# Will this change to a Trainium2 kernel pass its check?

The kernel runs 3 model parts in a row (internlm, longf, tinymoe) on the 8 cores of one Trainium2 chip. It is written with Tile and Bass and kept as a source tree under src/, which a build step joins into one file. The check builds it, runs it in the instruction-level simulator with the race detector on, and compares the outputs with a reference. The source before the change passes.

## The change

~~~diff
--- a/src/common/arena.py
+++ b/src/common/arena.py
@@ -1,23 +1,23 @@
 from src.common.types import BF, F32
 CONST = 16512
-R1 = CONST + 2624
+R1 = CONST + 2880
 R2 = R1 + 43904
-R4 = R2 + 26656
+R4 = R2 + 41248
 A = R4 + 10336
 PIECE = 12288
 B = A + 3 * PIECE
 C = B + 37888
-assert C + 52992 <= 229344
-SLOTS = [*(B + n * PIECE for n in range(3)), *(C + n * PIECE for n in range(4)), *(A + n * PIECE for n in range(3))]
+assert C + 3 * PIECE <= 229344
+SLOTS = [zone + n * PIECE for zone in (A, B, C) for n in range(3)]
 BANKS = {
-    0: "x transposed (chunks 0..7); internlm output, blocks 0..2 and 6, 7; y0 of tile 0 turned back; longf output; expert sum",
+    0: "x transposed (chunks 0..7); internlm output, blocks 0..2 and 6, 7; y0 of tile 0 turned back; longf output and down; expert sum",
     1: "x transposed (chunks 8..15); q/k transposed of tiles 3, 4; weights of unit 9; internlm output, blocks 3..5; y0 turned back; longf down; expert sum",
     2: "q/k/v, even tiles; scores of unit 9; longf k of tiles 2, 0; weights of odd longf units; longf up; expert sum",
     3: "q/k/v, odd tiles; scores of unit 9; longf q/v of tiles 2, 0; mix of odd longf units; longf up; gate, even",
     4: "q/k transposed of tiles 0..2, weights of a unit transposed; x1 transposed; up, even",
     5: "scores, even units (unit 8 takes 5 and 6); longf k of tile 1; longf up; gate, odd",
-    6: "scores, odd units; longf q/v of tile 1; norms; up, odd",
-    7: "mix of a unit; gates and selected rows of the expert layer",
+    6: "scores, odd units; longf q/v of tile 1; norms; longf down; up, odd",
+    7: "mix of a unit; gates of the expert layer; longf down; selected rows",
 }
 class Places:
     def __init__(self, tensors):
--- a/src/common/consts.py
+++ b/src/common/consts.py
@@ -6,9 +6,9 @@
     "ident": (CONST, (128, 128), BF), "ones": (CONST + 256, (128, 128), BF), "causal": (CONST + 512, (128, 128), BF),
     "near": (CONST + 768, (128, 128), BF), "far": (CONST + 1024, (128, 128), BF), "zero": (CONST + 1280, (128, 128), BF),
     "pair": (CONST + 1536, (128, 128), F32), "pick": (CONST + 2048, (128, 64), BF), "place": (CONST + 2176, (128, 192), BF),
-    "eps6": (CONST + 2560, (128, 1), F32), "eps5": (CONST + 2592, (128, 1), F32),
+    "eps6": (CONST + 2560, (128, 1), F32), "eps5": (CONST + 2592, (128, 1), F32), "quarter": (CONST + 2624, (128, 128), BF),
 }
-EPS, IDENT, CAUSAL, PAIR, RANKED = 4, 6, 7, 11, 17
+EPS, IDENT, CAUSAL, PAIR, RANKED = 4, 7, 8, 12, 18
 def pool(k):
     g, t, con = k.nc.gpsimd, k.t, k.s.con
     g.memset(t.ones, 1.0).then_inc(con, 1)
@@ -16,12 +16,13 @@
     g.memset(t.eps6, 1e-6).then_inc(con, 1)
     g.memset(t.eps5, 1e-5).then_inc(con, 1)
     g.memset(t.pair, 0.0).then_inc(con, 1)
-    g.wait_ge(con, 5)
+    g.memset(t.quarter, 0.25).then_inc(con, 1)
+    g.wait_ge(con, 6)
     g.affine_select(t.ident, t.ones, [[-1, 128]], ALU.is_equal, 0.0, base=0, channel_multiplier=1).then_inc(con, 1)
     g.affine_select(t.causal, t.zero, [[-1, 128]], ALU.is_ge, NEG, base=0, channel_multiplier=1).then_inc(con, 1)
     g.affine_select(t.pick, t.ones[:, 0:64], [[-2, 64]], ALU.is_equal, 0.0, base=-1, channel_multiplier=1).then_inc(con, 1)
     for n, off in enumerate((0, 64, -64)):
-        g.wait_ge(con, 8 + n)
+        g.wait_ge(con, 9 + n)
         g.affine_select(t.pair, t.pair, [[-1, 128]], ALU.not_equal, 0.5, base=off, channel_multiplier=1).then_inc(con, 1)
     for arm in g.switch_core_id(n=IDS):
         me, way = rank(arm), 1 if rank(arm) < 4 else -1
--- a/src/common/layernorm.py
+++ b/src/common/layernorm.py
@@ -8,7 +8,7 @@
     k.nc.tensor.wait_ge(k.s.st, 4 * r + 2)
     k.nc.tensor.matmul(paired(k), k.t.pair, k.t.mv, start=True, stop=True).then_inc(k.s.pr, 1)
 def paired(k):
-    return k.bank[6][:, 0:2]
+    return k.bank[4][:, 384:386]
 def spread_dve(k, r):
     dve, t, st = k.nc.vector, k.t, k.s.st
     dve.wait_ge(k.s.pr, r + 1)
--- a/src/common/stream.py
+++ b/src/common/stream.py
@@ -1,4 +1,4 @@
-RING, BIG, PARTS = 8, 4, 4
+RING, BIG, PARTS = 16, 4, 3
 def semaphores(tc):
     return [tc.alloc_semaphore(f"ring{n}") for n in range(RING)], [tc.alloc_semaphore(f"big{n}") for n in range(BIG)]
 def small(nc, ring, first, loads):
--- a/src/internlm/plan.py
+++ b/src/internlm/plan.py
@@ -38,7 +38,7 @@
     nc, src = k.nc, k.ins["internlm_w_o"].rearrange("(c p) n -> p c n", p=128)
     for arm in nc.sync.switch_core_id(n=IDS):
         for j in BIG_O:
-            for lo, to, n in columns_of(rank(arm)):
-                for c in (4 * j, 4 * j + 2):
-                    nc.sync.dma_start(k.t.wo[:, c : c + 2, to : to + n], src[:, c : c + 2, lo : lo + n]).then_inc(k.big[j % stream.BIG], 16)
+            (lo, to, n), (lo2, to2, n2) = columns_of(rank(arm))
+            for a, b, m in ((lo, to, n), (lo2, to2, n2 // 2), (lo2 + n2 // 2, to2 + n2 // 2, n2 // 2)):
+                nc.sync.dma_start(k.t.wo[:, 4 * j : 4 * j + 4, b : b + m], src[:, 4 * j : 4 * j + 4, a : a + m]).then_inc(k.big[j % stream.BIG], 16)
 
--- a/src/longf/attend.py
+++ b/src/longf/attend.py
@@ -21,14 +21,14 @@
     softmax.weigh_dve(k, u, where(u)[2])
 def turn_pe(k, u):
     softmax.turn_pe(k, u, where(u)[2], k.bank16[4 - 2 * (u % 2)], [(k.s.te, u - 1)])
-def turned_dve(k, u):
-    softmax.turned(k, u, where(u)[2], k.bank16[4 - 2 * (u % 2)], k.nc.vector)
+def turned_act(k, u):
+    softmax.turned(k, u, where(u)[2], k.bank16[4 - 2 * (u % 2)], k.nc.scalar)
 def mix_bank(k, u):
     return k.bank[7 - 4 * (u % 2)][0:64, 0:128]
 def mix_pe(k, u):
     t, h, n = where(u)
     softmax.mix_pe(k, u, mix_bank(k, u), [k.t.vv[:, j, 64 * h : 64 * h + 64] for j in range(n // 128)], [(k.s.me, max(u - 1, FIRST_UNIT))])
-def mixed_act(k, u):
+def mixed_dve(k, u):
     t, h, n = where(u)
-    softmax.mixed(k, u, mix_bank(k, u), k.t.lmix[:, h, 128 * t : 128 * t + 128], k.nc.scalar)
+    softmax.mixed(k, u, mix_bank(k, u), k.t.lmix[:, h, 128 * t : 128 * t + 128], k.nc.vector)
 
--- a/src/longf/config.py
+++ b/src/longf/config.py
@@ -1,7 +1,8 @@
 from src.internlm.config import LOADS as BEFORE
 WIDTH, HEADS, HEAD = 768, 3, 64
 CHUNKS = 6
-HIDDEN = 24
+HIDDEN = 6
+MATES = 4
 HALF = 384
 OWNERS = 2
 FIRST_UNIT = 10
@@ -9,7 +10,7 @@
 SCALE = 0.125
 LOCAL_TILE = ({1: 0, 2: 1, 3: 2}, {4: 0, 3: 1, 2: 2})
 LOCAL_TOKEN = (0, 64, 128, 192, 128, 192, 0, 64)
-LOAD_QK, LOAD_V, LOAD_BQK, LOAD_BV, LOAD_BO, LOAD_VEC, LOAD_BUP, LOAD_BDOWN = (BEFORE + n for n in (3, 4, 8, 9, 10, 18, 21, 22))
-LOADS = 23
-BIG_O, BIG_UP, BIG_DOWN, BIGS = 4, (5, 6, 7), (8, 9, 10), 11
+LOAD_QK, LOAD_V, LOAD_BQK, LOAD_BV, LOAD_BO, LOAD_VEC, LOAD_BUP, LOAD_BDOWN = (BEFORE + n for n in (3, 4, 8, 9, 10, 18, 19, 20))
+LOADS = 21
+BIG_O, BIG_UP, BIG_DOWN, BIGS = 4, 5, 6, 7
 
--- a/src/longf/finish.py
+++ b/src/longf/finish.py
@@ -1,8 +1,7 @@
 from src.common import layernorm
 from src.common.exchange import send, signal
 from src.common.routes import CORES, EIGHT, IDS, SIXTEEN, order, rank, to_any
-from src.common.types import ALU
-from src.longf.config import HALF, HEADS
+from src.longf.config import HEADS, MATES
 def clear_pool(k):
     g, s = k.nc.gpsimd, k.s
     g.memset(k.t.y1, 0.0).then_inc(s.zy1, 1)
@@ -14,10 +13,7 @@
     layernorm.pair_pe(k, 1)
 def dve(k):
     dve, t, s = k.nc.vector, k.t, k.s
-    dve.wait_ge(s.xf, 1)
-    dve.wait_ge(s.dn, 1)
-    dve.tensor_tensor(t.x1, k.bank[1][:, 0:HALF], t.x1, ALU.add).then_inc(s.zz, 1)
-    dve.wait_ge(s.zz, 1)
+    dve.wait_ge(s.zz, 3)
     layernorm.stats_dve(k, 1, t.x1)
     layernorm.spread_dve(k, 1)
     layernorm.centre_dve(k, t.x1, t.vec[:, 2])
@@ -33,6 +29,7 @@
 def arrived_pool(k):
     g = k.nc.gpsimd
     g.wait_ge(k.s.x3s, SIXTEEN * 4 * HEADS)
+    g.wait_ge(k.s.x4s, SIXTEEN * 3 * MATES)
     g.wait_ge(k.s.y1s, EIGHT)
     for arm in g.switch_core_id(n=IDS):
         if rank(arm) == 0:
--- a/src/longf/mlp.py
+++ b/src/longf/mlp.py
@@ -1,6 +1,8 @@
+from src.common.exchange import send
+from src.common.routes import IDS, SIXTEEN, order, rank, to_near
 from src.common.stream import BIG, PARTS, RING
 from src.common.types import ACT
-from src.longf.config import BIG_DOWN, BIG_UP, CHUNKS, FIRST_UNIT, HALF, HIDDEN, LOAD_BDOWN, LOAD_BUP, UNITS
+from src.longf.config import BIG_DOWN, BIG_UP, CHUNKS, FIRST_UNIT, HALF, HIDDEN, LOAD_BDOWN, LOAD_BUP, MATES, UNITS
 ROWS = (2, 3, 5)
 def turn_pe(k):
     pe, s = k.nc.tensor, k.s
@@ -12,37 +14,50 @@
 def turned_dve(k):
     k.nc.vector.wait_ge(k.s.xt, 1)
     k.nc.vector.tensor_copy(k.t.x1T.rearrange("p c h t -> p (c h t)"), k.bank16[4][:, 0:HALF]).then_inc(k.s.xv, 1)
+def share_pool(k):
+    g, t, s = k.nc.gpsimd, k.t, k.s
+    g.wait_ge(s.xv, 1)
+    for arm in g.switch_core_id(n=IDS):
+        me = rank(arm)
+        for peer in order(me)[::2]:
+            send(g, to_near(arm, peer), t.xg[:, me % MATES].rearrange("p c h t -> p (c h t)"), t.x1T.rearrange("p c h t -> p (c h t)"), s.x4r, s.x4s)
 def up_pe(k, q):
     pe, t, s, acc = k.nc.tensor, k.t, k.s, k.bank[ROWS[q]]
     if q == 0:
-        for j in range(LOAD_BUP - 2, LOAD_BUP + 1):
-            pe.wait_ge(k.ring[j % RING], 16 * (j // RING + 1))
+        pe.wait_ge(k.ring[LOAD_BUP % RING], 16 * (LOAD_BUP // RING + 1))
+        pe.wait_ge(k.big[BIG_UP % BIG], 16 * PARTS * (BIG_UP // BIG + 1))
         pe.wait_ge(s.me, FIRST_UNIT + UNITS)
-        pe.wait_ge(s.xv, 1)
-    pe.wait_ge(k.big[BIG_UP[q] % BIG], 16 * PARTS * (BIG_UP[q] // BIG + 1))
-    for f in range(8):
-        pe.matmul(acc[:, 64 * f : 64 * f + 64], t.rows[32 * q : 32 * q + 1, 128 * f : 128 * f + 128], t.ones[32 * q : 32 * q + 1, 0:64], start=f == 0, stop=False, skip_group_check=True)
-    for f in range(8):
-        lo = 128 * (8 * q + f)
+    for f in range(2):
+        lo = 128 * (2 * q + f)
+        ones = t.ones[0:1, :].unsqueeze(1).to_broadcast([1, 2, 128])
+        pe.matmul(acc[:, 256 * f : 256 * f + 256], t.rows[0:1, lo : lo + 128], ones, start=f == 0, stop=False, skip_group_check=True)
+    if q == 0:
+        pe.wait_ge(s.x4r, SIXTEEN * MATES)
+    for f in range(2):
+        lo = 128 * (2 * q + f)
         for c in range(CHUNKS):
-            last = pe.matmul(acc[:, 64 * f : 64 * f + 64], t.wu[:, c, lo : lo + 128], t.x1T[:, c % 3, c // 3], start=False, stop=c == CHUNKS - 1, skip_group_check=True)
+            last = pe.matmul(acc[:, 256 * f : 256 * f + 256], t.wu[:, c, lo : lo + 128], t.xg[:, :, c % 3, c // 3], start=False, stop=c == CHUNKS - 1, skip_group_check=True)
     last.then_inc(s.up, 1)
 def gelu_act(k, q):
     k.nc.scalar.wait_ge(k.s.up, q + 1)
-    k.nc.scalar.activation(k.t.hid[:, 8 * q : 8 * q + 8], k.bank[ROWS[q]].rearrange("p (f t) -> p f t", f=8), ACT.Gelu_apprx_tanh).then_inc(k.s.ge, 1)
-def down_pe(k, q):
-    pe, t, s = k.nc.tensor, k.t, k.s
-    y = [k.bank[1][64 * h : 64 * h + 64, 0:HALF] for h in range(2)]
+    k.nc.scalar.activation(k.t.hid[:, 2 * q : 2 * q + 2].rearrange("p f t -> p (f t)"), k.bank[ROWS[q]], ACT.Gelu_apprx_tanh).then_inc(k.s.ge, 1)
+def output_of(k, tile):
+    return k.every[:, 6 * tile : 6 * tile + 2].rearrange("p b n -> p (b n)")[:, 0:768]
+def down_pe(k, tile, q):
+    pe, t, s, y = k.nc.tensor, k.t, k.s, output_of(k, tile)
+    parts = ((0, 512), (512, 768))
     if q == 0:
-        pe.wait_ge(s.nv, 2)
-        pe.wait_ge(k.ring[LOAD_BDOWN % RING], 16 * (LOAD_BDOWN // RING + 1))
-        for h in range(2):
-            pe.matmul(y[h], t.ones[32:33, 0:64], t.rows[32:33, 1024 + HALF * h : 1024 + HALF * h + HALF], start=True, stop=False, skip_group_check=True)
-    pe.wait_ge(k.big[BIG_DOWN[q] % BIG], 16 * PARTS * (BIG_DOWN[q] // BIG + 1))
+        if tile == 0:
+            pe.wait_ge(s.nv, 2)
+            pe.wait_ge(s.gp, 4)
+            pe.wait_ge(k.ring[LOAD_BDOWN % RING], 16 * (LOAD_BDOWN // RING + 1))
+            pe.wait_ge(k.big[BIG_DOWN % BIG], 16 * PARTS * (BIG_DOWN // BIG + 1))
+        for lo, hi in parts:
+            pe.matmul(y[:, lo:hi], t.quarter[32:33, :], t.rows[32:33, lo:hi], start=True, stop=False, skip_group_check=True)
     pe.wait_ge(s.ge, q + 1)
-    for f in range(8 * q, 8 * q + 8):
-        for h in range(2):
-            last = pe.matmul(y[h], t.hid[:, f], t.wd[:, f, HALF * h : HALF * h + HALF], start=False, stop=f == HIDDEN - 1, skip_group_check=True)
+    for f in (2 * q, 2 * q + 1):
+        for lo, hi in parts:
+            last = pe.matmul(y[:, lo:hi], t.hid[:, f, 128 * tile : 128 * tile + 128], t.wd[:, f, lo:hi], start=False, stop=f == HIDDEN - 1, skip_group_check=True)
     if q == 2:
         last.then_inc(s.dn, 1)
 
--- a/src/longf/output.py
+++ b/src/longf/output.py
@@ -12,7 +12,7 @@
     pe.wait_ge(s.x2o, EIGHT * 3 * OWNERS)
     y = [k.bank[0][64 * h : 64 * h + 64, 0:HALF] for h in range(2)]
     for h in range(2):
-        pe.matmul(y[h], t.ones[0:1, 0:64], t.rows[0:1, 1024 + HALF * h : 1024 + HALF * h + HALF], start=True, stop=False, skip_group_check=True)
+        pe.matmul(y[h], t.ones[0:1, 0:64], t.rows[0:1, 768 + HALF * h : 768 + HALF * h + HALF], start=True, stop=False, skip_group_check=True)
     for c in range(3):
         for h in range(2):
             pe.matmul(y[h][:, 128 * c : 128 * c + 128], t.lown[:, h, c], t.ident, start=False, stop=False, skip_group_check=True)
@@ -31,7 +31,8 @@
     layernorm.spread_dve(k, 0)
     layernorm.centre_dve(k, y, t.vec[:, 0])
     layernorm.scale_dve(k, 0, 1, t.x1b, t.vec[:, 1]).then_inc(s.xb, 1)
-    layernorm.scale_dve(k, 0, 1, t.x1, t.vec[:, 1]).then_inc(s.xf, 1)
+def rest_dve(k):
+    layernorm.scale_dve(k, 0, 1, k.t.x1, k.t.vec[:, 1]).then_inc(k.s.xf, 1)
 def act(k):
     layernorm.deviation_act(k, 0)
 
--- /dev/null
+++ b/src/longf/parts.py
@@ -0,0 +1,30 @@
+from src.common.exchange import send
+from src.common.routes import IDS, SIXTEEN, order, rank, to_near
+from src.common.types import ALU
+from src.longf.config import HALF, MATES
+from src.longf.mlp import output_of
+def copy_dve(k):
+    k.nc.vector.wait_ge(k.s.dn, 1)
+    k.nc.vector.tensor_copy(k.t.part2[:, 0], output_of(k, 0)).then_inc(k.s.dc, 1)
+def copy_act(k):
+    k.nc.scalar.wait_ge(k.s.dn, 2)
+    k.nc.scalar.copy(k.t.part2[:, 1], output_of(k, 1)).then_inc(k.s.dd, 1)
+def pool(k, tile):
+    g, t, s = k.nc.gpsimd, k.t, k.s
+    g.wait_ge(s.dd if tile else s.dc, 1)
+    for arm in g.switch_core_id(n=IDS):
+        me = rank(arm)
+        for peer in order(me)[::2]:
+            rows = slice(64 * (peer % 2), 64 * (peer % 2) + 64)
+            for h in range(2 if peer % MATES // 2 == tile else 0):
+                send(g, to_near(arm, peer), t.got2[64 * h : 64 * h + 64, me % MATES], t.part2[rows, tile, HALF * h : HALF * h + HALF], s.x4b, s.x4s)
+def add_dve(k):
+    dve, t, zz = k.nc.vector, k.t, k.s.zz
+    dve.wait_ge(k.s.x4b, SIXTEEN * 2 * MATES)
+    dve.tensor_tensor(t.got2[:, 0:2], t.got2[:, 0:2], t.got2[:, 2:4], ALU.add).then_inc(zz, 1)
+    dve.wait_ge(k.s.xf, 1)
+    dve.wait_ge(zz, 1)
+    dve.tensor_tensor(t.x1, t.x1, t.got2[:, 0], ALU.add).then_inc(zz, 1)
+    dve.wait_ge(zz, 2)
+    dve.tensor_tensor(t.x1, t.x1, t.got2[:, 1], ALU.add).then_inc(zz, 1)
+
--- a/src/longf/plan.py
+++ b/src/longf/plan.py
@@ -1,22 +1,23 @@
 from src.common import stream
-from src.common.arena import A, C, R1, R2
+from src.common.arena import C, R1, R2
 from src.common.types import BF, F32
-from src.internlm.config import LOADS as BEFORE, TILES
+from src.internlm.config import LOADS as BEFORE
 from src.longf.config import BIG_O, HALF
 PLACES = {
     "q": (R2, (128, 2, 256), BF), "kk": (R2 + 1024, (128, 2, 384), BF), "vv": (R2 + 2560, (128, 3, 192), BF),
     "lx": (R2 + 3712, (128, 3, 2, 3, 128), BF), "lown": (R2 + 8320, (128, 2, 3, 64), BF), "lmix": (R2 + 9088, (64, 3, 256), BF),
     "mixo": (R2 + 10624, (128, 6, 64), BF), "tmp": (R2 + 11392, (128, 384), F32), "x1": (R2 + 12928, (128, 384), F32),
-    "x1b": (R2 + 14464, (128, 384), BF), "x1T": (R2 + 15232, (128, 3, 2, 64), BF), "hid": (R2 + 16000, (128, 24, 64), BF),
-    "y1b": (R2 + 19072, (128, 384), BF), "rows": (R2 + 19840, (128, 1792), BF), "vec": (R2 + 23424, (128, 4, 384), BF),
-    "bqk": (R2 + 26496, (128, 4), BF), "bqf": (R2 + 26528, (128, 4), F32), "bn": (R2 + 26560, (128, 6), F32), "mv": (R2 + 26592, (128, 2), F32),
-    "ln": (R2 + 26624, (128, 8), F32),
-    "wqk": (C, (128, 6, 384), BF), "wv2": (C + 4608, (128, 6, 192), BF), "wo2": (C + 6912, (128, 6, 768), BF), "wu": (C + 16128, (128, 6, 3072), BF),
-    "wd": (A, (128, 24, 768), BF), "y1": (R1 + 1664, (128, 8, 384), BF),
+    "x1b": (R2 + 14464, (128, 384), BF), "x1T": (R2 + 15232, (128, 3, 2, 64), BF), "xg": (R2 + 16000, (128, 4, 3, 2, 64), BF), "hid": (R2 + 19072, (128, 6, 256), BF),
+    "part2": (R2 + 22144, (128, 2, 768), F32), "got2": (R2 + 28288, (128, 4, 384), F32),
+    "y1b": (R2 + 34432, (128, 384), BF), "rows": (R2 + 35200, (128, 1536), BF), "vec": (R2 + 38016 + 256, (128, 4, 384), BF),
+    "bqk": (R2 + 41088 + 256, (128, 4), BF), "bqf": (R2 + 41376, (128, 4), F32), "bn": (R2 + 41408, (128, 6), F32), "mv": (R2 + 41440, (128, 2), F32),
+    "ln": (R2 + 41472, (128, 8), F32),
+    "wqk": (C, (128, 6, 384), BF), "wv2": (C + 4608, (128, 6, 192), BF), "wo2": (C + 6912, (128, 6, 768), BF),
+    "wu": (C + 16128, (128, 6, 768), BF), "wd": (C + 25344, (128, 6, 768), BF), "y1": (R1 + 1664, (128, 8, 384), BF),
 }
-LOCAL = "bb lk lq ld la lo st pr rs ct xb xf xt xv up ge dn zz yb zy1".split()
-REMOTE = ["x2r0", "x2r1", "x2r2", "x2o", "x3r", "y1c", "y1r"]
-SENT = ["x2s", "x3s", "y1cs", "y1s"]
+LOCAL = "bb lk lq ld la lo st pr rs ct xb xf xt xv up ge dn dc dd zz yb zy1".split()
+REMOTE = ["x2r0", "x2r1", "x2r2", "x2o", "x3r", "x4r", "x4b", "y1c", "y1r"]
+SENT = ["x2s", "x3s", "x4s", "y1cs", "y1s"]
 def load(k):
     t, ins = k.t, k.ins
     get = lambda n: ins["longf_" + n]
@@ -28,19 +29,15 @@
         (t.wqk[:, :, 256:320], by_chunk("w_q")[:, :, 128:192]), (t.wqk[:, :, 320:384], by_chunk("w_k")[:, :, 128:192]), (t.wv2, by_chunk("w_v")),
         (t.bqk[:, 0:1], column("b_q", 0, 128)), (t.bqk[:, 1:2], column("b_k", 0, 128)),
         (t.bqk[0:64, 2:3], column("b_q", 128, 192)), (t.bqk[64:128, 2:3], column("b_k", 128, 192)),
-        (t.rows[64:65, 1024:1216], row("b_v", 0, 192)), (t.rows[0:1, 1024:1792], row("b_o", 0, 768)),
+        (t.rows[64:65, 0:192], row("b_v", 0, 192)), (t.rows[0:1, 768:1536], row("b_o", 0, 768)),
     ]
     for j, n in enumerate(("g_a", "b_a", "g_m", "b_m")):
         loads += [(t.vec[64 * h : 64 * h + 64, j], row(n, HALF * h, HALF * h + HALF).to_broadcast([64, HALF])) for h in range(2)]
-    loads += [(t.rows[32 * q : 32 * q + 1, 0:1024], row("b_up", 1024 * q, 1024 * q + 1024)) for q in range(3)]
-    loads.append((t.rows[32:33, 1024:1792], row("b_down", 0, 768)))
+    loads += [(t.rows[0:1, 0:768], row("b_up", 0, 768)), (t.rows[32:33, 0:768], row("b_down", 0, 768))]
     stream.small(k.nc, k.ring, BEFORE, loads)
 def load_big(k):
     t = k.t
     by_chunk = lambda n: k.ins["longf_" + n].rearrange("(c p) n -> p c n", p=128)
-    out = [(t.wo2[:, 3 * h : 3 * h + 3, lo : lo + HALF], by_chunk("w_o")[:, 3 * h : 3 * h + 3, lo : lo + HALF]) for h in range(2) for lo in (0, HALF)]
-    up = [[(t.wu[:, :, lo : lo + 256], by_chunk("w_up")[:, :, lo : lo + 256]) for lo in range(1024 * n, 1024 * n + 1024, 256)] for n in range(3)]
-    down = [[(t.wd[:, f : f + 4, lo : lo + HALF], by_chunk("w_down")[:, f : f + 4, lo : lo + HALF]) for f in (8 * n, 8 * n + 4) for lo in (0, HALF)] for n in range(3)]
-    room = [[(k.s.tx, 2 * TILES), (k.s.sq, 3 * TILES)], [(k.s.acc, TILES)], []]
-    stream.large(k.nc, k.big, BIG_O, [(out, []), *((u, []) for u in up), *zip(down, room)])
+    pairs = lambda dst, src: [(dst[:, c : c + 2], src[:, c : c + 2]) for c in (0, 2, 4)]
+    stream.large(k.nc, k.big, BIG_O, [(pairs(dst, by_chunk(n)), []) for dst, n in ((t.wo2, "w_o"), (t.wu, "w_up"), (t.wd, "w_down"))])
 
--- a/src/longf/project.py
+++ b/src/longf/project.py
@@ -29,7 +29,7 @@
     if l < 2:
         for c in range(CHUNKS):
             pe.matmul(acc[:, 0:128], t.wqk[:, c, 0:128], x[c], start=c == 0, stop=c == CHUNKS - 1, skip_group_check=True)
-    pe.matmul(acc[:, 128:320], t.ones[64:65, :], t.rows[64:65, 1024:1216], start=True, stop=False, skip_group_check=True)
+    pe.matmul(acc[:, 128:320], t.ones[64:65, :], t.rows[64:65, 0:192], start=True, stop=False, skip_group_check=True)
     for c in range(CHUNKS):
         last = pe.matmul(acc[:, 128:320], x[c], t.wv2[:, c], start=False, stop=c == CHUNKS - 1, skip_group_check=True)
     last.then_inc(s.lq, 1)
--- a/src/main.py
+++ b/src/main.py
@@ -9,7 +9,8 @@
 def input_shard_spec():
     return {
         **{f"internlm_{n}": (None, EIGHT) for n in ("w_q", "w_k", "w_v")},
-        **{f"longf_{n}": (None, FOUR) for n in ("w_q", "w_k", "w_v")}, **{f"longf_{n}": (FOUR,) for n in ("b_q", "b_k", "b_v")},
+        **{f"longf_{n}": (None, FOUR) for n in ("w_q", "w_k", "w_v", "w_up")}, "longf_w_down": (FOUR, None),
+        **{f"longf_{n}": (FOUR,) for n in ("b_q", "b_k", "b_v", "b_up")},
         **{f"tinymoe_{n}": (EIGHT, None, None) for n in ("w_gate", "w_up", "w_down")}, "tinymoe_gates": (None, EIGHT),
     }
 def section(k, name, begun, outputs, programs):
--- a/src/schedule.py
+++ b/src/schedule.py
@@ -1,7 +1,7 @@
 from src.common import consts
 from src.internlm import attend, deliver, gather, heads, norm, output, plan, project, turn
 from src.longf import attend as lattend
-from src.longf import finish, handover, mlp, scatter
+from src.longf import finish, handover, mlp, parts, scatter
 from src.longf import output as loutput
 from src.longf import plan as lplan
 from src.longf import project as lproject
@@ -52,8 +52,9 @@
     attend.turn_pe(k, 9)
     attend.mix_pe(k, 8)
     attend.mix_pe(k, 9)
-    output.pe(k, 0)
-    output.pe(k, 1)
+    for n in range(3):
+        output.pe(k, n)
+    deliver.pe(k)
 def attention_act(k):
     k.nc.scalar.preload_act_table_set("natural_log_exp_and_others")
     norm.act(k, 0)
@@ -82,6 +83,7 @@
     attend.exp_act(k, 9)
     attend.turned_act(k, 8)
     attend.turned_act(k, 9)
+    deliver.act(k)
 def attention_dve(k):
     for i in range(2):
         for b in range(2):
@@ -118,8 +120,8 @@
     attend.mixed_dve(k, 8)
     attend.mixed_dve(k, 9)
     deliver.clear_dve(k)
-    output.dve(k, 0)
-    output.dve(k, 1)
+    for n in range(3):
+        output.dve(k, n)
 def attention_pool(k):
     consts.pool(k)
     project.sums(k, 0, k.nc.gpsimd)
@@ -137,7 +139,7 @@
     gather.sent_pool(k)
 UNITS = range(10, 16)
 def longf_sp(k):
-    mplan.load_pieces(k, 0, 10)
+    mplan.load_pieces(k, 0, 6)
 def longf_pe(k):
     for n in range(3):
         lproject.pe(k, n)
@@ -145,20 +147,20 @@
     lattend.scores_pe(k, 11)
     for u in UNITS:
         lattend.turn_pe(k, u)
+        if u > 10:
+            lattend.mix_pe(k, u - 1)
         if u + 2 in UNITS:
             lattend.scores_pe(k, u + 2)
-        lattend.mix_pe(k, u)
+    lattend.mix_pe(k, 15)
     gates.pe(k)
     gates.gain_pe(k)
-    output.pe(k, 2)
-    deliver.pe(k)
     loutput.pe(k)
     mlp.turn_pe(k)
     for q in range(3):
         mlp.up_pe(k, q)
-        if q:
-            mlp.down_pe(k, q - 1)
-    mlp.down_pe(k, 2)
+    for tile in range(2):
+        for q in range(3):
+            mlp.down_pe(k, tile, q)
     finish.pe(k)
     enter.pair_pe(k)
     enter.pick_pe(k)
@@ -168,14 +170,15 @@
     lattend.exp_act(k, 10)
     lattend.exp_act(k, 11)
     for u in UNITS:
+        lattend.turned_act(k, u)
         if u + 2 in UNITS:
             lattend.exp_act(k, u + 2)
-        lattend.mixed_act(k, u)
-    deliver.act(k)
     loutput.act(k)
+    k.nc.scalar.preload_act_table_set("gelu_apprx_tanh_and_others")
     for q in range(3):
         mlp.gelu_act(k, q)
     k.nc.scalar.preload_act_table_set("natural_log_exp_and_others")
+    parts.copy_act(k)
     finish.act(k)
     enter.squares_act(k)
     enter.rms_act(k)
@@ -187,25 +190,32 @@
     lattend.max_dve(k, 11)
     for u in UNITS:
         lattend.weigh_dve(k, u)
+        if u > 10:
+            lattend.mixed_dve(k, u - 1)
         if u + 2 in UNITS:
             lattend.max_dve(k, u + 2)
-        lattend.turned_dve(k, u)
+    lattend.mixed_dve(k, 15)
     gates.diagonal_dve(k)
     gates.dve(k)
-    output.dve(k, 2)
     loutput.dve(k)
     mlp.turned_dve(k)
+    loutput.rest_dve(k)
+    parts.copy_dve(k)
+    parts.add_dve(k)
     finish.dve(k)
     enter.scale_dve(k)
     enter.gain_dve(k)
 def longf_pool(k):
     handover.sent_pool(k)
+    deliver.pool(k)
     scatter.pool(k)
-    deliver.pool(k)
+    mlp.share_pool(k)
+    parts.pool(k, 0)
+    parts.pool(k, 1)
     enter.pool(k)
     deliver.arrived_pool(k)
 def experts_sp(k):
-    mplan.load_pieces(k, 10, 15)
+    mplan.load_pieces(k, 6, 15)
 def experts_pe(k):
     for e in range(5):
         experts.pe(k, "gate", e)
--- a/src/tinymoe/down.py
+++ b/src/tinymoe/down.py
@@ -8,6 +8,8 @@
     pe.wait_ge(s.hd, e + 1)
     for b in range(3):
         y = k.bank[b][0:TOKENS]
+        if e == 0 and b == 0:
+            pe.wait_ge(s.dc, 1)
         for f in range(BLOCKS):
             last = pe.matmul(y, t.hid3[:, e % 2, f], getattr(t, f"piece{j}")[:, f, 512 * b : 512 * b + 512], start=e == 0 and f == 0, stop=False, skip_group_check=True)
         if e == EXPERTS - 1:
--- a/src/tinymoe/enter.py
+++ b/src/tinymoe/enter.py
@@ -8,11 +8,11 @@
 def pair_pe(k):
     k.nc.tensor.wait_ge(k.s.rq, 1)
     k.nc.tensor.wait_ge(k.s.yb, 1)
-    k.nc.tensor.matmul(k.bank[6][:, 0:1], k.t.pair, k.t.ln[:, 4:5], start=True, stop=True).then_inc(k.s.rq, 1)
+    k.nc.tensor.matmul(k.bank[4][:, 388:389], k.t.pair, k.t.ln[:, 4:5], start=True, stop=True).then_inc(k.s.rq, 1)
 def rms_act(k):
     a, t, rq = k.nc.scalar, k.t, k.s.rq
     a.wait_ge(rq, 2)
-    a.activation(t.ln[:, 5:6], k.bank[6][:, 0:1], ACT.Ln, scale=1.0 / HALF, bias=t.eps6).then_inc(rq, 1)
+    a.activation(t.ln[:, 5:6], k.bank[4][:, 388:389], ACT.Ln, scale=1.0 / HALF, bias=t.eps6).then_inc(rq, 1)
     a.wait_ge(rq, 3)
     a.activation(t.ln[:, 6:7], t.ln[:, 5:6], ACT.Exp, scale=-0.5).then_inc(rq, 1)
 def scale_dve(k):
@@ -20,7 +20,7 @@
     k.nc.vector.tensor_scalar(k.t.xn, k.t.y1b, k.t.ln[:, 6:7], None, ALU.mult).then_inc(k.s.xs, 1)
 def pick_pe(k):
     pe, t = k.nc.tensor, k.t
-    pe.wait_ge(k.s.gp, 4)
+    pe.wait_ge(k.s.dd, 1)
     pe.wait_ge(k.s.xs, 1)
     for c in range(CHUNKS // 2):
         h, lo = c // 3, 128 * (c % 3)
--- a/src/tinymoe/plan.py
+++ b/src/tinymoe/plan.py
@@ -1,11 +1,12 @@
 from src.common import stream
 from src.common.arena import R1, R2, R4, SLOTS
 from src.common.types import BF, F32
+from src.internlm.config import TILES
 from src.longf.config import BIGS
-from src.tinymoe.config import CHUNKS, HALF, LOAD_GATES, PIECES, WIDTH
+from src.tinymoe.config import CHUNKS, LOAD_GATES, PIECES, WIDTH
 PLACES = {
     "h": (R1 + 41600, (128, 3, 12, 32), BF), "y2": (R1 + 7808, (96, 1536), BF), "part": (R2 + 3712, (96, 1536), F32),
-    "sg": (R2 + 16000, (128, 2, 4, 96), F32), "hid3": (R2 + 12928, (128, 2, 4, 96), BF), "s1": (R2 + 19840, (96, 4, 192), F32),
+    "sg": (R2 + 19072, (128, 2, 4, 96), F32), "hid3": (R2 + 12928, (128, 2, 4, 96), BF), "s1": (R2 + 35200, (96, 4, 192), F32),
     "got": (R4, (96, 8, 192), F32), "gm12": (R4 + 6144, (12, 128), BF), "gm": (R4 + 6400, (128, 12), BF), "gt": (R4 + 6432, (96, 5), BF),
     "gtf": (R4 + 6464, (96, 5), F32), "gb": (R4 + 6496, (128, 5, 96), F32), "xn": (R4 + 8416, (128, 384), BF), "hown": (R4 + 9184, (128, 12, 32), BF),
     "tb": (R4 + 9952, (96, 192), BF), "diag": (R2 + 3712, (96, 5, 96), BF),
@@ -17,14 +18,12 @@
 def room(k, j):
     s = k.s
     if j < 3:
+        return [(s.tx, 2 * TILES), (s.sq, 3 * TILES), (s.acc, TILES)]
+    if j < 6:
         return [(s.oo, 3)]
-    if j < 4:
-        return [(s.lk, 3), (s.lq, 3), (s.lo, 1)]
-    if j < 7:
-        return [(s.up, 3)]
-    if j < 10:
-        return [(s.dn, 1)]
-    return [(s.mg, 1), (s.mu, 1), (s.mg, 2), (s.mu, 2), (s.dw, 1)][j - 10 : j - 9]
+    if j < 9:
+        return [(s.lk, 3), (s.lq, 3), (s.lo, 1), (s.up, 3), (s.dn, 2)]
+    return [(s.mg, 1), (s.mu, 1), (s.mg, 2), (s.mu, 2), (s.dw, 1), (s.mg, 3)][j - 9 : j - 8]
 def load_small(k):
     by_row = k.ins["tinymoe_g_m"].rearrange("(c p) -> c p", c=CHUNKS)
     stream.small(k.nc, k.ring, LOAD_GATES, [(k.t.gt, k.ins["tinymoe_gates"][:]), (k.t.gm12, by_row)])
@@ -34,9 +33,9 @@
         kind, e = PIECES[j]
         dst, src = getattr(k.t, f"piece{j}"), k.ins["tinymoe_w_" + kind][e].rearrange("(c p) n -> p c n", p=128)
         if kind == "down":
-            parts = [(dst[:, :, lo : lo + HALF], src[:, :, lo : lo + HALF]) for lo in range(0, WIDTH, HALF)]
+            parts = [(dst[:, :, lo : lo + 512], src[:, :, lo : lo + 512]) for lo in range(0, WIDTH, 512)]
         else:
-            parts = [(dst[:, c : c + 3], src[:, c : c + 3]) for c in range(0, CHUNKS, 3)]
+            parts = [(dst[:, c : c + 4], src[:, c : c + 4]) for c in range(0, CHUNKS, 4)]
         loads.append((parts, room(k, j)))
     stream.large(k.nc, k.big, BIGS + lo, loads)
 
~~~

## Review

No result has been printed yet; the change moves memory zones, ring and big semaphores, PSUM banks and the longf feed-forward layer. The next question is what order the attention section gives PE before the moved output.pe(2) and deliver.pe.

~~~text
$ cat -n src/schedule.py | sed -n '1,80p'
1	from src.common import consts
2	from src.internlm import attend, deliver, gather, heads, norm, output, plan, project, turn
3	from src.longf import attend as lattend
4	from src.longf import finish, handover, mlp, scatter
5	from src.longf import output as loutput
6	from src.longf import plan as lplan
7	from src.longf import project as lproject
8	from src.tinymoe import down, enter, experts, gates, reduce
9	from src.tinymoe import plan as mplan
10	def attention_sp(k):
11	    plan.load(k)
12	    plan.load_output(k)
13	    lplan.load(k)
14	    mplan.load_small(k)
15	    lplan.load_big(k)
16	def attention_pe(k):
17	    turn.pe(k, 0)
18	    turn.pe(k, 1)
19	    project.pe(k, 0, 0, 16)
20	    project.pe(k, 1, 0, 8)
21	    turn.pe(k, 2)
22	    project.pe(k, 1, 8, 16)
23	    for i in range(2, 5):
24	        u = 2 * (i - 2)
25	        project.pe(k, i, 0, 3)
26	        if u:
27	            attend.mix_pe(k, u - 1)
28	        heads.pe(k, i - 2)
29	        project.pe(k, i, 3, 8)
30	        attend.scores_pe(k, u)
31	        attend.scores_pe(k, u + 1)
32	        if i < 4:
33	            turn.pe(k, i + 1)
34	        project.pe(k, i, 8, 12)
35	        if i == 4:
36	            heads.pe(k, 3)
37	        attend.turn_pe(k, u)
38	        project.pe(k, i, 12, 16)
39	        attend.mix_pe(k, u)
40	        attend.turn_pe(k, u + 1)
41	    attend.scores_pe(k, 6)
42	    attend.scores_pe(k, 7)
43	    attend.mix_pe(k, 5)
44	    heads.pe(k, 4)
45	    attend.turn_pe(k, 6)
46	    attend.scores_pe(k, 8)
47	    attend.scores_pe(k, 9)
48	    attend.mix_pe(k, 6)
49	    attend.turn_pe(k, 7)
50	    attend.mix_pe(k, 7)
51	    attend.turn_pe(k, 8)
52	    attend.turn_pe(k, 9)
53	    attend.mix_pe(k, 8)
54	    attend.mix_pe(k, 9)
55	    output.pe(k, 0)
56	    output.pe(k, 1)
57	def attention_act(k):
58	    k.nc.scalar.preload_act_table_set("natural_log_exp_and_others")
59	    norm.act(k, 0)
60	    norm.act(k, 1)
61	    norm.act(k, 2)
62	    project.value_act(k, 0)
63	    for i in range(2, 5):
64	        u = 2 * (i - 2)
65	        heads.act(k, i - 2)
66	        project.value_act(k, i - 1)
67	        if i < 4:
68	            norm.act(k, i + 1)
69	        attend.exp_act(k, u)
70	        attend.exp_act(k, u + 1)
71	        if i == 4:
72	            heads.act(k, 3)
73	        attend.turned_act(k, u)
74	        attend.turned_act(k, u + 1)
75	    attend.exp_act(k, 6)
76	    attend.exp_act(k, 7)
77	    project.value_act(k, 4)
78	    heads.act(k, 4)
79	    attend.turned_act(k, 6)
80	    attend.turned_act(k, 7)
~~~

The next question is how src/main.py builds the sections, banks and input shards.

~~~text
$ cat -n src/main.py | sed -n '1,40p'
1	from types import SimpleNamespace
2	from src import schedule
3	from src.common import arena, consts, stream
4	from src.internlm import plan as internlm
5	from src.longf import plan as longf
6	from src.tinymoe import plan as tinymoe
7	EIGHT = ("core_a", "core_b", "hbm")
8	FOUR = ("core_b", "hbm")
9	def input_shard_spec():
10	    return {
11	        **{f"internlm_{n}": (None, EIGHT) for n in ("w_q", "w_k", "w_v")},
12	        **{f"longf_{n}": (None, FOUR) for n in ("w_q", "w_k", "w_v")}, **{f"longf_{n}": (FOUR,) for n in ("b_q", "b_k", "b_v")},
13	        **{f"tinymoe_{n}": (EIGHT, None, None) for n in ("w_gate", "w_up", "w_down")}, "tinymoe_gates": (None, EIGHT),
14	    }
15	def section(k, name, begun, outputs, programs):
16	    k.t.used.clear()
17	    done = {}
18	    with k.tc.tile_critical(name=name, done=done):
19	        k.nc.sync.nop().then_inc(begun, 1)
20	        for program in programs:
21	            program(k)
22	        done[begun, 1] = [k.every, *(k.t.tensors[n] for n in sorted(k.t.used - set(outputs)))]
23	        done.update({(sem, 1): [k.t.tensors[n]] for n, sem in outputs.items()})
24	def tile_stack_internlm_longf_tinymoe_kernel(tc, ins, outs):
25	    nc = tc.nc
26	    k = SimpleNamespace(nc=nc, tc=tc, ins=ins, outs=outs)
27	    k.ring, k.big = stream.semaphores(tc)
28	    k.t = arena.place(nc, {**consts.PLACES, **internlm.PLACES, **longf.PLACES, **tinymoe.PLACES})
29	    k.bank, k.bank16, k.every = arena.banks(nc)
30	    sems = {n: tc.alloc_semaphore(n, fresh=True) for n in internlm.REMOTE + longf.REMOTE + tinymoe.REMOTE}
31	    sems |= {n: tc.alloc_semaphore(n) for n in internlm.LOCAL + longf.LOCAL + tinymoe.LOCAL + internlm.SENT + longf.SENT + tinymoe.SENT}
32	    sems |= {n: tc.alloc_semaphore(n) for n in ("go1", "go2", "go3", "y0d", "y1d", "y2d")}
33	    k.s = SimpleNamespace(**sems)
34	    section(k, "attention", k.s.go1, {}, schedule.ATTENTION)
35	    section(k, "longf", k.s.go2, {"y0": k.s.y0d}, schedule.LONGF)
36	    nc.sync.dma_start(outs[0].rearrange("(i p) n -> p i n", p=128), k.t.y0)
37	    section(k, "experts", k.s.go3, {"y1": k.s.y1d, "y2": k.s.y2d}, schedule.EXPERTS)
38	    for h in range(2):
39	        nc.sync.dma_start(outs[1].rearrange("(r t) (h n) -> h t r n", t=64, h=2)[h], k.t.y1[64 * h : 64 * h + 64])
40	    nc.sync.dma_start(outs[2][:], k.t.y2)
~~~

The next question is in what order and with what semaphores src/internlm/plan.py loads the internlm tiles.

~~~text
$ cat -n src/internlm/plan.py | sed -n '1,43p'
1	from src.common import stream
2	from src.common.arena import A, B, R1, R4
3	from src.common.routes import IDS, rank
4	from src.common.types import BF, F32
5	from src.internlm.config import BIG_O, CHUNKS, FIRST, LOAD_XO, TILES, columns_of, tile_of
6	PLACES = {
7	    "gain": (R1, (128, 16), BF), "cs": (R1 + 32, (128, 2, 5, 64), BF), "ssq": (R1 + 1312, (128, 8), F32), "rms": (R1 + 1344, (128, 8), F32),
8	    "lnv": (R1 + 1376, (128, 8), F32), "stat": (R1 + 1408, (128, 16, 4), F32), "rot": (R1 + 1664, (128, 2, 4, 3, 64), F32),
9	    "qk": (R1 + 7808, (128, 2, 3, 128), BF), "qkT": (R1 + 9344, (128, 3, 640), BF), "v": (R1 + 13184, (128, 5, 128), BF), "hT": (R1 + 14464, (128, 2, 16, 128), BF),
10	    "p": (R1 + 22656, (128, 2, 640), BF), "pn": (R1 + 25216, (128, 2, 640), BF), "pT": (R1 + 27776, (128, 2, 640), BF),
11	    "mine": (R1 + 30336, (128, 5, 256), BF), "xo": (R1 + 32896, (128, 1024), BF), "xo0": (R1 + 34944, (32, 1024), BF),
12	    "yT": (R1 + 36992, (128, 8, 128), BF), "yT0": (R1 + 39040, (128, 8, 32), BF), "yn": (R1 + 39552, (128, 1024), BF), "yn0": (R1 + 30336, (32, 1024), BF),
13	    "junk": (R4, (128, 2048), BF), "y0": (R1 + 1664, (128, 5, 2048), BF),
14	    "x": (A, (128, 5, 2048), BF), "wq": (A + 20480, (128, 16, 256), BF), "wk": (A + 28672, (128, 16, 128), BF), "wv": (A + 32768, (128, 16, 128), BF),
15	    "wo": (B, (128, 16, 1024), BF), "mixT": (B + 32768, (128, 8, 2, 160), BF),
16	}
17	LOCAL = "con sq tx xe acc rp ra ve kt ke sc mx ex rc nm pt te pv me oo ys nt nv zy".split()
18	REMOTE = ["x1r0", "x1r1", "y0c", "y0r"]
19	SENT = ["x1s", "y0cs", "y0s"]
20	def load(k):
21	    nc, t, ins = k.nc, k.t, k.ins
22	    x = [(t.x[:, i], ins["internlm_x"][128 * i : 128 * i + 128, :]) for i in range(TILES)]
23	    by_chunk = lambda n: ins["internlm_" + n].rearrange("(p c) n -> p c n", c=CHUNKS)
24	    w = [(dst[:, 8 * h : 8 * h + 8], by_chunk(n)[:, 8 * h : 8 * h + 8]) for h in range(2) for dst, n in ((t.wq, "w_q"), (t.wk, "w_k"), (t.wv, "w_v"))]
25	    by_tile = lambda n: ins["internlm_" + n].rearrange("(i p) e -> p i e", p=128)
26	    gain = (t.gain, ins["internlm_g_a"].rearrange("(p c) -> p c", c=CHUNKS))
27	    turn = [(t.cs[:, 0], by_tile("cos")), (t.cs[:, 1], by_tile("sin"))]
28	    stream.small(nc, k.ring, 0, [*x[0:2], gain, *w, x[2], *turn, *x[3:5]])
29	    for j in range(LOAD_XO - 3, LOAD_XO + 1):
30	        nc.sync.wait_ge(k.ring[j % stream.RING], 16 * (j // stream.RING))
31	    for arm in nc.sync.switch_core_id(n=IDS):
32	        me = rank(arm)
33	        rows = [(t.xo, 128 * tile_of(me), 128), (t.xo0, FIRST * (tile_of(me) - 1), FIRST)]
34	        own = [(dst[:, to : to + n], ins["internlm_x"][r : r + m, lo : lo + n]) for dst, r, m in rows for lo, to, n in columns_of(me)]
35	        for j, (dst, src) in enumerate(own, LOAD_XO - 3):
36	            nc.sync.dma_start(dst, src).then_inc(k.ring[j % stream.RING], 16)
37	def load_output(k):
38	    nc, src = k.nc, k.ins["internlm_w_o"].rearrange("(c p) n -> p c n", p=128)
39	    for arm in nc.sync.switch_core_id(n=IDS):
40	        for j in BIG_O:
41	            for lo, to, n in columns_of(rank(arm)):
42	                for c in (4 * j, 4 * j + 2):
43	                    nc.sync.dma_start(k.t.wo[:, c : c + 2, to : to + n], src[:, c : c + 2, lo : lo + n]).then_inc(k.big[j % stream.BIG], 16)
~~~

The next question is what the common helper src/common/stream.py does for counts.

~~~text
$ grep -rnE 'wait_ge|then_inc|def |RING|range|assert|return|for |dve\.|activation' src/common/stream.py
1:RING, BIG, PARTS = 8, 4, 4
2:def semaphores(tc):
3:    return [tc.alloc_semaphore(f"ring{n}") for n in range(RING)], [tc.alloc_semaphore(f"big{n}") for n in range(BIG)]
4:def small(nc, ring, first, loads):
5:    for j, (dst, src) in enumerate(loads, first):
6:        if j >= RING:
7:            nc.sync.wait_ge(ring[j % RING], 16 * (j // RING))
8:        nc.sync.dma_start(dst, src).then_inc(ring[j % RING], 16)
9:def large(nc, big, first, loads):
10:    for j, (parts, credits) in enumerate(loads, first):
11:        assert len(parts) == PARTS
13:            nc.sync.wait_ge(big[j % BIG], 16 * PARTS * (j // BIG))
14:        for sem, value in credits:
15:            nc.sync.wait_ge(sem, value)
16:        for dst, src in parts:
17:            nc.sync.dma_start(dst, src).then_inc(big[j % BIG], 16)
~~~

Hazard one: the last 96 bytes of new vec (R2+38272 to R2+41344) and all of bqk, bqf, bn, mv and ln lie past new R4 (R2+41248), under junk (R4, 4096 bytes). The other hazards are PSUM banks and slot reuse. Which entries of src/longf/plan.py load vec and bqk, behind which waits?

~~~text
$ cat -n src/longf/plan.py | sed -n '1,45p'
1	from src.common import stream
2	from src.common.arena import A, C, R1, R2
3	from src.common.types import BF, F32
4	from src.internlm.config import LOADS as BEFORE, TILES
5	from src.longf.config import BIG_O, HALF
6	PLACES = {
7	    "q": (R2, (128, 2, 256), BF), "kk": (R2 + 1024, (128, 2, 384), BF), "vv": (R2 + 2560, (128, 3, 192), BF),
8	    "lx": (R2 + 3712, (128, 3, 2, 3, 128), BF), "lown": (R2 + 8320, (128, 2, 3, 64), BF), "lmix": (R2 + 9088, (64, 3, 256), BF),
9	    "mixo": (R2 + 10624, (128, 6, 64), BF), "tmp": (R2 + 11392, (128, 384), F32), "x1": (R2 + 12928, (128, 384), F32),
10	    "x1b": (R2 + 14464, (128, 384), BF), "x1T": (R2 + 15232, (128, 3, 2, 64), BF), "hid": (R2 + 16000, (128, 24, 64), BF),
11	    "y1b": (R2 + 19072, (128, 384), BF), "rows": (R2 + 19840, (128, 1792), BF), "vec": (R2 + 23424, (128, 4, 384), BF),
12	    "bqk": (R2 + 26496, (128, 4), BF), "bqf": (R2 + 26528, (128, 4), F32), "bn": (R2 + 26560, (128, 6), F32), "mv": (R2 + 26592, (128, 2), F32),
13	    "ln": (R2 + 26624, (128, 8), F32),
14	    "wqk": (C, (128, 6, 384), BF), "wv2": (C + 4608, (128, 6, 192), BF), "wo2": (C + 6912, (128, 6, 768), BF), "wu": (C + 16128, (128, 6, 3072), BF),
15	    "wd": (A, (128, 24, 768), BF), "y1": (R1 + 1664, (128, 8, 384), BF),
16	}
17	LOCAL = "bb lk lq ld la lo st pr rs ct xb xf xt xv up ge dn zz yb zy1".split()
18	REMOTE = ["x2r0", "x2r1", "x2r2", "x2o", "x3r", "y1c", "y1r"]
19	SENT = ["x2s", "x3s", "y1cs", "y1s"]
20	def load(k):
21	    t, ins = k.t, k.ins
22	    get = lambda n: ins["longf_" + n]
23	    by_chunk = lambda n: get(n).rearrange("(c p) n -> p c n", p=128)
24	    column = lambda n, lo, hi: get(n)[lo:hi].unsqueeze(1)
25	    row = lambda n, lo, hi: get(n)[lo:hi].unsqueeze(0)
26	    loads = [
27	        (t.wqk[:, :, 0:128], by_chunk("w_q")[:, :, 0:128]), (t.wqk[:, :, 128:256], by_chunk("w_k")[:, :, 0:128]),
28	        (t.wqk[:, :, 256:320], by_chunk("w_q")[:, :, 128:192]), (t.wqk[:, :, 320:384], by_chunk("w_k")[:, :, 128:192]), (t.wv2, by_chunk("w_v")),
29	        (t.bqk[:, 0:1], column("b_q", 0, 128)), (t.bqk[:, 1:2], column("b_k", 0, 128)),
30	        (t.bqk[0:64, 2:3], column("b_q", 128, 192)), (t.bqk[64:128, 2:3], column("b_k", 128, 192)),
31	        (t.rows[64:65, 1024:1216], row("b_v", 0, 192)), (t.rows[0:1, 1024:1792], row("b_o", 0, 768)),
32	    ]
33	    for j, n in enumerate(("g_a", "b_a", "g_m", "b_m")):
34	        loads += [(t.vec[64 * h : 64 * h + 64, j], row(n, HALF * h, HALF * h + HALF).to_broadcast([64, HALF])) for h in range(2)]
35	    loads += [(t.rows[32 * q : 32 * q + 1, 0:1024], row("b_up", 1024 * q, 1024 * q + 1024)) for q in range(3)]
36	    loads.append((t.rows[32:33, 1024:1792], row("b_down", 0, 768)))
37	    stream.small(k.nc, k.ring, BEFORE, loads)
38	def load_big(k):
39	    t = k.t
40	    by_chunk = lambda n: k.ins["longf_" + n].rearrange("(c p) n -> p c n", p=128)
41	    out = [(t.wo2[:, 3 * h : 3 * h + 3, lo : lo + HALF], by_chunk("w_o")[:, 3 * h : 3 * h + 3, lo : lo + HALF]) for h in range(2) for lo in (0, HALF)]
42	    up = [[(t.wu[:, :, lo : lo + 256], by_chunk("w_up")[:, :, lo : lo + 256]) for lo in range(1024 * n, 1024 * n + 1024, 256)] for n in range(3)]
43	    down = [[(t.wd[:, f : f + 4, lo : lo + HALF], by_chunk("w_down")[:, f : f + 4, lo : lo + HALF]) for f in (8 * n, 8 * n + 4) for lo in (0, HALF)] for n in range(3)]
44	    room = [[(k.s.tx, 2 * TILES), (k.s.sq, 3 * TILES)], [(k.s.acc, TILES)], []]
45	    stream.large(k.nc, k.big, BIG_O, [(out, []), *((u, []) for u in up), *zip(down, room)])
~~~

For the overlap hazard the next question is which instructions over the whole of src/ touch junk, vec, bqk, bqf and got.

~~~text
$ grep -rnE 'junk|t\.vec|bqk|bqf|t\.got\b|t\.bn\b' src
src/tinymoe/reduce.py:24:                send(g, to_any(arm, peer), t.got[:, rank(arm)], t.part[:, SLICE * peer : SLICE * peer + SLICE], s.x6r, s.x6s)
src/tinymoe/reduce.py:28:    dve.tensor_tensor(t.s1, t.got[:, 0:4], t.got[:, 4:8], ALU.add).then_inc(su, 1)
src/tinymoe/layer.py:6:    junk = pools.work.tile([64, 768], BF, name="mjunk")
src/tinymoe/layer.py:8:    nc.scalar.activation(junk[:], k.y1b[:], ACT.Square, accum_out=rms[:])
src/internlm/norm.py:10:    a.activation(t.junk, t.x[:, i], ACT.Square, accum_out=t.ssq[:, i : i + 1]).then_inc(sq, 1)
src/internlm/layer.py:21:        junk = pools.work.tile([128, D], BF, name="junk")
src/internlm/layer.py:23:        nc.scalar.activation(junk[:], xt[:], ACT.Square, accum_out=rms[:])
src/internlm/plan.py:13:    "junk": (R4, (128, 2048), BF), "y0": (R1 + 1664, (128, 5, 2048), BF),
src/common/layernorm.py:4:    dve.bn_stats(t.bn, src).then_inc(st, 1)
src/common/layernorm.py:6:    dve.bn_aggr(t.mv, t.bn).then_inc(st, 1)
src/longf/output.py:32:    layernorm.centre_dve(k, y, t.vec[:, 0])
src/longf/output.py:33:    layernorm.scale_dve(k, 0, 1, t.x1b, t.vec[:, 1]).then_inc(s.xb, 1)
src/longf/output.py:34:    layernorm.scale_dve(k, 0, 1, t.x1, t.vec[:, 1]).then_inc(s.xf, 1)
src/longf/layer.py:26:    bq = pools.keep.tile([128, 2, 2], BF, name="lbqk")
src/longf/project.py:11:    dve.tensor_copy(t.bqf[:, 1:3], t.bqk[:, 1:3])
src/longf/project.py:12:    dve.tensor_scalar(t.bqf[:, 0:1], t.bqk[:, 0:1], SCALE, None, ALU.mult).then_inc(k.s.bb, 1)
src/longf/project.py:42:    dve.tensor_scalar(t.kk[:, 0, here], acc[:, 0:128], t.bqf[:, 1:2], None, ALU.add)
src/longf/project.py:44:        dve.tensor_scalar(t.q[0:64, 1, here], acc[0:64, 128:256], t.bqf[0:64, 2:3], SCALE, ALU.add, ALU.mult)
src/longf/project.py:45:    dve.tensor_scalar(t.kk[0:64, 1, here], acc[64:128, 128:256], t.bqf[64:128, 2:3], None, ALU.add).then_inc(k.s.ld, 1)
src/longf/project.py:52:        a.activation(t.q[:, 0, 128 * l : 128 * l + 128], acc[:, 0:128], ACT.Identity, bias=t.bqf[:, 0:1], scale=SCALE)
src/longf/plan.py:12:    "bqk": (R2 + 26496, (128, 4), BF), "bqf": (R2 + 26528, (128, 4), F32), "bn": (R2 + 26560, (128, 6), F32), "mv": (R2 + 26592, (128, 2), F32),
src/longf/plan.py:29:        (t.bqk[:, 0:1], column("b_q", 0, 128)), (t.bqk[:, 1:2], column("b_k", 0, 128)),
src/longf/plan.py:30:        (t.bqk[0:64, 2:3], column("b_q", 128, 192)), (t.bqk[64:128, 2:3], column("b_k", 128, 192)),
src/longf/plan.py:34:        loads += [(t.vec[64 * h : 64 * h + 64, j], row(n, HALF * h, HALF * h + HALF).to_broadcast([64, HALF])) for h in range(2)]
src/longf/finish.py:23:    layernorm.centre_dve(k, t.x1, t.vec[:, 2])
src/longf/finish.py:24:    layernorm.scale_dve(k, 1, 2, t.y1b, t.vec[:, 3]).then_inc(s.yb, 1)
~~~

The old arena ended ln at R2+26656, exactly at R4, so nothing of longf lay in R4 before. The next question is how src/internlm/norm.py writes junk and what its writes wait for.

~~~text
$ cat -n src/internlm/norm.py | sed -n '1,14p'
1	from src.common.consts import EPS
2	from src.common.stream import RING
3	from src.common.types import ACT
4	from src.internlm.config import LOAD_X, WIDTH
5	def act(k, i):
6	    a, t, sq, j = k.nc.scalar, k.t, k.s.sq, LOAD_X[i]
7	    if i == 0:
8	        a.wait_ge(k.s.con, EPS)
9	    a.wait_ge(k.ring[j % RING], 16 * (j // RING + 1))
10	    a.activation(t.junk, t.x[:, i], ACT.Square, accum_out=t.ssq[:, i : i + 1]).then_inc(sq, 1)
11	    a.wait_ge(sq, 3 * i + 1)
12	    a.activation(t.lnv[:, i : i + 1], t.ssq[:, i : i + 1], ACT.Ln, scale=1.0 / WIDTH, bias=t.eps6).then_inc(sq, 1)
13	    a.wait_ge(sq, 3 * i + 2)
14	    a.activation(t.rms[:, i : i + 1], t.lnv[:, i : i + 1], ACT.Exp, scale=-0.5).then_inc(sq, 1)
~~~

The slot hazard needs the piece order: new room gives mg 1, mu 1, mg 2, mu 2, dw 1, mg 3 for pieces 9 to 14. The next question is where src/tinymoe/plan.py puts each piece and which loads follow.

~~~text
$ cat -n src/tinymoe/plan.py | sed -n '1,41p'
1	from src.common import stream
2	from src.common.arena import R1, R2, R4, SLOTS
3	from src.common.types import BF, F32
4	from src.longf.config import BIGS
5	from src.tinymoe.config import CHUNKS, HALF, LOAD_GATES, PIECES, WIDTH
6	PLACES = {
7	    "h": (R1 + 41600, (128, 3, 12, 32), BF), "y2": (R1 + 7808, (96, 1536), BF), "part": (R2 + 3712, (96, 1536), F32),
8	    "sg": (R2 + 16000, (128, 2, 4, 96), F32), "hid3": (R2 + 12928, (128, 2, 4, 96), BF), "s1": (R2 + 19840, (96, 4, 192), F32),
9	    "got": (R4, (96, 8, 192), F32), "gm12": (R4 + 6144, (12, 128), BF), "gm": (R4 + 6400, (128, 12), BF), "gt": (R4 + 6432, (96, 5), BF),
10	    "gtf": (R4 + 6464, (96, 5), F32), "gb": (R4 + 6496, (128, 5, 96), F32), "xn": (R4 + 8416, (128, 384), BF), "hown": (R4 + 9184, (128, 12, 32), BF),
11	    "tb": (R4 + 9952, (96, 192), BF), "diag": (R2 + 3712, (96, 5, 96), BF),
12	    **{f"piece{j}": (SLOTS[j % len(SLOTS)], (128, 4, 1536) if kind == "down" else (128, 12, 512), BF) for j, (kind, _) in enumerate(PIECES)},
13	}
14	LOCAL = "gp gq rq xs hp hw mg mu sl sb hd dw yy pd pa su zy2".split()
15	REMOTE = ["x5r", "x6r", "x7r"]
16	SENT = ["x5s", "x6s", "x7s"]
17	def room(k, j):
18	    s = k.s
19	    if j < 3:
20	        return [(s.oo, 3)]
21	    if j < 4:
22	        return [(s.lk, 3), (s.lq, 3), (s.lo, 1)]
23	    if j < 7:
24	        return [(s.up, 3)]
25	    if j < 10:
26	        return [(s.dn, 1)]
27	    return [(s.mg, 1), (s.mu, 1), (s.mg, 2), (s.mu, 2), (s.dw, 1)][j - 10 : j - 9]
28	def load_small(k):
29	    by_row = k.ins["tinymoe_g_m"].rearrange("(c p) -> c p", c=CHUNKS)
30	    stream.small(k.nc, k.ring, LOAD_GATES, [(k.t.gt, k.ins["tinymoe_gates"][:]), (k.t.gm12, by_row)])
31	def load_pieces(k, lo, hi):
32	    loads = []
33	    for j in range(lo, hi):
34	        kind, e = PIECES[j]
35	        dst, src = getattr(k.t, f"piece{j}"), k.ins["tinymoe_w_" + kind][e].rearrange("(c p) n -> p c n", p=128)
36	        if kind == "down":
37	            parts = [(dst[:, :, lo : lo + HALF], src[:, :, lo : lo + HALF]) for lo in range(0, WIDTH, HALF)]
38	        else:
39	            parts = [(dst[:, c : c + 3], src[:, c : c + 3]) for c in range(0, CHUNKS, 3)]
40	        loads.append((parts, room(k, j)))
41	    stream.large(k.nc, k.big, BIGS + lo, loads)
~~~

The next question is what the tinymoe files wait for, and where PIECES and LOAD_GATES are set, over all of src/tinymoe.

~~~text
$ grep -rnE '^PIECES|^LOAD_GATES|^CHUNKS, |k\.(ring|big)|wait_ge\((k\.)?s\.(mg|mu|dw|hd|si|gp|xs|dc|rq|yb)|bank\[' src/tinymoe
src/tinymoe/gates.py:8:    dve.wait_ge(k.ring[LOAD_GATES % RING], 16 * (LOAD_GATES // RING + 1))
src/tinymoe/gates.py:17:    pe.wait_ge(s.gp, 2)
src/tinymoe/gates.py:19:    pe.matmul(k.bank[7][:, 0 : EXPERTS * TOKENS], t.ones[0:TOKENS, :], t.diag.rearrange("t e u -> t (e u)"), start=True, stop=True).then_inc(s.gq, 1)
src/tinymoe/gates.py:21:    k.nc.tensor.wait_ge(k.ring[LOAD_GAIN % RING], 16 * (LOAD_GAIN // RING + 1))
src/tinymoe/gates.py:22:    k.nc.tensor.wait_ge(k.s.gp, 3)
src/tinymoe/gates.py:27:    dve.tensor_copy(t.gb.rearrange("p e t -> p (e t)"), k.bank[7][:, 0 : EXPERTS * TOKENS]).then_inc(s.gp, 1)
src/tinymoe/down.py:7:    pe.wait_ge(k.big[(BIGS + j) % BIG], 16 * PARTS * ((BIGS + j) // BIG + 1))
src/tinymoe/down.py:8:    pe.wait_ge(s.hd, e + 1)
src/tinymoe/down.py:10:        y = k.bank[b][0:TOKENS]
src/tinymoe/experts.py:8:    return k.bank[BANK[kind][e % 2]][:, 0 : BLOCKS * TOKENS]
src/tinymoe/experts.py:16:    pe.wait_ge(k.big[(BIGS + j) % BIG], 16 * PARTS * ((BIGS + j) // BIG + 1))
src/tinymoe/experts.py:25:        a.wait_ge(s.hd, e - 1)
src/tinymoe/experts.py:26:    a.wait_ge(s.mg, e + 1)
src/tinymoe/experts.py:34:        dve.wait_ge(s.dw, e - 1)
src/tinymoe/experts.py:36:    dve.wait_ge(s.mu, e + 1)
src/tinymoe/reduce.py:13:    k.nc.vector.tensor_copy(k.t.part[:, 512 * b : 512 * b + 512], k.bank[b][0:TOKENS]).then_inc(k.s.pd, 1)
src/tinymoe/reduce.py:17:    k.nc.scalar.copy(k.t.part[:, 512 * b : 512 * b + 512], k.bank[b][0:TOKENS]).then_inc(k.s.pa, 1)
src/tinymoe/config.py:10:LOAD_GATES, LOAD_GAIN = FIRST + BEFORE, FIRST + BEFORE + 1
src/tinymoe/config.py:11:PIECES = [("gate", 0), ("up", 0), ("gate", 1), ("up", 1), ("down", 0), ("gate", 2), ("up", 2), ("down", 1),
src/tinymoe/plan.py:30:    stream.small(k.nc, k.ring, LOAD_GATES, [(k.t.gt, k.ins["tinymoe_gates"][:]), (k.t.gm12, by_row)])
src/tinymoe/plan.py:41:    stream.large(k.nc, k.big, BIGS + lo, loads)
src/tinymoe/enter.py:6:    k.nc.scalar.wait_ge(k.s.yb, 1)
src/tinymoe/enter.py:9:    k.nc.tensor.wait_ge(k.s.rq, 1)
src/tinymoe/enter.py:10:    k.nc.tensor.wait_ge(k.s.yb, 1)
src/tinymoe/enter.py:11:    k.nc.tensor.matmul(k.bank[6][:, 0:1], k.t.pair, k.t.ln[:, 4:5], start=True, stop=True).then_inc(k.s.rq, 1)
src/tinymoe/enter.py:15:    a.activation(t.ln[:, 5:6], k.bank[6][:, 0:1], ACT.Ln, scale=1.0 / HALF, bias=t.eps6).then_inc(rq, 1)
src/tinymoe/enter.py:19:    k.nc.vector.wait_ge(k.s.rq, 4)
src/tinymoe/enter.py:23:    pe.wait_ge(k.s.gp, 4)
src/tinymoe/enter.py:24:    pe.wait_ge(k.s.xs, 1)
src/tinymoe/enter.py:27:        last = pe.matmul(k.bank[7][:, ROWS * c : ROWS * c + ROWS], t.xn[:, lo : lo + 128], t.pick[:, ROWS * h : ROWS * h + ROWS], start=True, stop=True, skip_group_check=True)
src/tinymoe/enter.py:32:    rows = k.bank[7][:, 0 : ROWS * CHUNKS // 2].rearrange("p (c t) -> p c t", c=CHUNKS // 2)
~~~

The tinymoe grep showed PIECES starting gate0, up0, gate1, up1, down0, gate2 and bank 7 used by gates; in the diff longf down waits for gp 4 before it takes that bank. For the overlap, norm.py line 10 writes the whole of junk behind a wait for ring[LOAD_X[i]] (for tile 0 also for con; lines 11 and 13 wait for sq), while plan.py lines 29 to 37 load bqk and vec through stream.small, which waits for ring counts. No line read orders the two. Which docs lines say how the race detector judges unordered writes by DMA and by an engine?

~~~text
$ grep -rnE '[Rr]ace|happens.before|unordered|clobber' docs
(library or docs, not printed)
~~~

The docs grep gave no rule on races in its 40 lines. Does the Tile page say whether a tile_critical section adds waits between overlapping accesses inside it?

~~~text
$ grep -rnE 'inside (a|the) (critical|section)|tile_critical.*(semaphore|sync|wait|order)|[Rr]ace' docs/trainium-docs/programming-models/02-tile.md
(library or docs, not printed)
~~~

02-tile.md line 118 answered: between the instructions of a critical section's own body Tile puts in no waits. Rooms, PARTS 3 and bank hand-overs matched on the lines read; the junk overlap stays unguarded. The race detector's rule was not shown in full, so its report is likely rather than read. Does the check on the changed kernel report a race between the DMAs into bqk or vec and the scalar write of junk?

## Verdict

1. The change enlarges R2, adds exchange of longf parts, moves wd into C, cuts SLOTS to nine, and sets RING 16, PARTS 3.
2. Deciding hazard: R4 becomes R2+41248, but vec spans R2+38272 to R2+41344, bqk starts at R2+41344, and bqf, bn, mv, ln reach R2+41504. So the last 96 bytes of vec[:, 3] and all of bqk lie in junk (R4, 128x2048 BF, 4096 bytes). Before, ln ended at R2+26656, exactly R4.
3. norm.py line 10 writes all of junk on the scalar engine for tiles 0 to 4, waiting on ring[LOAD_X[i]]. lplan.load sends bqk and vec from the sync queue in the same section; stream.small waits for ring counts, plan.load and load_output for no scalar semaphore. 02-tile.md line 118: between the instructions of a critical section's own body Tile puts in no waits. Nothing read orders the writes: the hazard likely fires.
4. Slots: A waits for tx, sq, acc; B for oo 3; C for lk, lq, lo, up 3, dn 2; reuse of 9 to 13 matches gate0, up0, gate1, up1, down0, and entry 14 agrees with gate2, mg 3. The slot hazard is closed.
5. Banks: dc guards banks 0 and 1, dd 6 and 7, gp 4 bank 7. The bank hazard is closed.
6. A later bad read weighs less; likely the race is reported first.

Forecast: data race.

## The check

~~~text
tile_stack_internlm_longf_tinymoe.py: 37 modules, 1406 lines
E   concourse.bass_interp.WorkerRaceCondition: Worker process crashed during simulation: 1 (exit code 1), 2 (exit code 1), 3 (exit code 1), 4 (exit code 1), 5 (exit code 1), 6 (exit code 1), 7 (exit code 1), 8 (exit code 1)
E   Worker 1 raised bass_rust.RaceCondition: Single-core race (core 0)
E   WRITE(timed_kernel/bqk_153) without proper synchronization with prior op WRITE(timed_kernel/junk_127) which is Activation instruction #24, but this WRITE is only synchronized with Activation instructions through #0. The current op is SDMA packets on HWDGE queue of SP (qSPDynamicHW) engines 0,1,2,3,4,5,6,7,8,9,10,11,12,13,14,15 (#35 on engine 0).
E   Prior Instruction I-11220 : ACT Activation wait:S[ring13]>=16 out=[dt.bfloat16@timed_kernel/junk_127_set:[[2048, 128], [1, 2048]], dt.float32@timed_kernel/ssq_108_set+4:[[8, 128], [1, 1]]] in=[dt.bfloat16@timed_kernel/x_129_set+8192:[[10240, 128], [1, 2048]], 0, 1, 0] func=ActivationFunctionType.Square  update:S[sq]++1 layer=timed_kernel
E   Current Instruction I-2535 :  SP DMACopy wait:S[ring7]>=16 out=[dt.bfloat16@timed_kernel/bqk_153_set:[[4, 128], [1, 1]]] in=[dt.bfloat16@longf_b_q_set:[[1, 128], [1, 1]]] queue=qSPDynamicHW mode=Copy oob_is_err=True cce_op=AluOpType.bypass single_packet=False ant_dge_precooked=True  update:S[ring7]+=16 layer=timed_kernel
E   Prior WRITE AP: PhysicalAccessPattern(ap=[[2048, 128], [1, 2048]], offset=0, dtype=dt.bfloat16, dynamic_ap_info=None, memref='timed_kernel/junk_127', memsetref='timed_kernel/junk_127_set', shape_register=None, bass_ap=None)
E   Current WRITE AP: PhysicalAccessPattern(ap=[[4, 128], [1, 1]], offset=0, dtype=dt.bfloat16, dynamic_ap_info=None, memref='timed_kernel/bqk_153', memsetref='timed_kernel/bqk_153_set', shape_register=None, bass_ap=None)
E   Shadow view of prior WRITE:13
E   Shadow view of current WRITE:357
E   Prior Instruction Traceback:
E     File "test_sim_stack_internlm_longf_tinymoe.py", line 1161, in test_tile_stack_internlm_longf_tinymoe
E       _rtest()
E     File "test_sim_stack_internlm_longf_tinymoe.py", line 867, in test_tile_stack_internlm_longf_tinymoe
E       _ret = tile_stack_internlm_longf_tinymoe_kernel(tc, ins, outs)
E     File "src/main.py:35, in tile_stack_internlm_longf_tinymoe_kernel
E       section(k, "attention", k.s.go1, {}, schedule__ATTENTION)
E     File "src/main.py:22, in section
E       program(k)
E     File "src/schedule.py:69, in schedule__attention_act
E       internlm_norm__act(k, i + 1)
E     File "src/internlm/norm.py:10, in internlm_norm__act
E       a.activation(t.junk, t.x[:, i], common_types__ACT.Square, accum_out=t.ssq[:, i : i + 1]).then_inc(sq, 1)
E   Current Instruction Traceback:
E     File "test_sim_stack_internlm_longf_tinymoe.py", line 1161, in test_tile_stack_internlm_longf_tinymoe
E       _rtest()
E     File "test_sim_stack_internlm_longf_tinymoe.py", line 867, in test_tile_stack_internlm_longf_tinymoe
E       _ret = tile_stack_internlm_longf_tinymoe_kernel(tc, ins, outs)
E     File "src/main.py:35, in tile_stack_internlm_longf_tinymoe_kernel
E       section(k, "attention", k.s.go1, {}, schedule__ATTENTION)
E     File "src/main.py:22, in section
E       program(k)
E     File "src/schedule.py:13, in schedule__attention_sp
E       longf_plan__load(k)
E     File "src/longf/plan.py:37, in longf_plan__load
E       common_stream__small(k.nc, k.ring, internlm_config__LOADS, loads)
E     File "src/common/stream.py:8, in common_stream__small
E       nc.sync.dma_start(dst, src).then_inc(ring[j % common_stream__RING], 16)
E   caused by RuntimeError: in instruction I-2535: OpDebugInfo(OpDebugInfoData { op_name: None, tensorizer_id: None, filename: Some("tile_stack_internlm_longf_tinymoe.py"), lineno: Some(318), bass_funcname: Some("common_stream__small"), kernel_name: Some("test_tile_stack_internlm_longf_tinymoe:timed_kernel"), 
E   (The other workers' errors are in this exception's `raised`, and on stderr.)
1 failed
~~~

## Finding the cause

The verdict's question is answered: the check reports a WRITE to bqk by SDMA packets of the SP queue against a prior WRITE to junk by Activation instruction #24. This patch moves R4 past ln. Does the check pass once no longf tile shares bytes with R4?

The message names a WRITE of bqk by the SP queue's DMA (src/longf/plan.py line 37, through src/common/stream.py line 8) against a WRITE of junk by the scalar engine (src/internlm/norm.py line 10). In the changed src/common/arena.py, R4 = R2 + 41248, while the changed longf PLACES put vec at R2 + 38272 with 3072 bytes, bqk at R2 + 41344 and ln at R2 + 41472 with 32 bytes, so R2 is used up to R2 + 41504. junk starts at R4 and takes 4096 bytes per partition, so it covers bqk. The DMA waits for ring7 at 16 and the scalar write for ring13 at 16, and neither waits for the other. The line that set it off is R4 = R2 + 41248, which is 256 bytes short.

~~~diff
--- a/src/common/arena.py
+++ b/src/common/arena.py
@@ -2,7 +2,7 @@
 CONST = 16512
 R1 = CONST + 2880
 R2 = R1 + 43904
-R4 = R2 + 41248
+R4 = R2 + 41504
 A = R4 + 10336
 PIECE = 12288
 B = A + 3 * PIECE
~~~

C + 3 * PIECE becomes 226752, from 16512 + 2880 + 43904 + 41504 + 10336 + 36864 + 37888 + 36864, which is under 229344, so the assert holds. The reported race on bqk and junk should disappear, and the kernel likely passes.

~~~text
tile_stack_internlm_longf_tinymoe.py: 37 modules, 1406 lines
Relative error of output 0 in the simulator: 3.439e-03
Relative error of output 1 in the simulator: 5.621e-03
Relative error of output 2 in the simulator: 6.649e-03
1 passed
~~~

## Why

The change set R4 = R2 + 41248 in src/common/arena.py, while its PLACES in src/longf/plan.py put bqk at R2 + 41344 and ended ln at R2 + 41504. The tile junk, 4096 bytes per partition from R4, therefore covered bqk. In the reported pair the SP queue's DMA into bqk waited for ring7 at 16, the scalar write of junk for ring13 at 16, and the check raised RaceCondition. With R4 = R2 + 41504 as the one edit, the check passed. The runs do not isolate junk's overlap with vec, bqf, bn, mv and ln.

In the two versions that passed, R4 began exactly where ln ended; in the one that failed, R4 began 256 bytes earlier, and two unordered writes met in shared bytes.

Read before the verdict: src/schedule.py:1-80, src/main.py:1-40, src/internlm/plan.py:1-43, src/longf/plan.py:1-45, src/internlm/norm.py:1-14, src/tinymoe/plan.py:1-41.
